# Will this change to a Trainium2 kernel pass its check?

The kernel runs 3 model parts in a row (vith, minicpm2, bitnet) on the 8 cores of one Trainium2 chip. It is written with Tile and Bass and kept as a source tree under src/, which a build step joins into one file. The check builds it, runs it in the instruction-level simulator with the race detector on, and compares the outputs with a reference. The source before the change passes.

## The change

~~~diff
--- a/src/common/banks.py
+++ b/src/common/banks.py
@@ -1,10 +1,11 @@
 PRODUCTS = (0, 1)
 WIDE = (0, 1, 3, 4)
+HIGH = (3, 4, 5, 6)
 SUM = 2
 LN_STAT = 7
 SCORES = (3, 4, 5)
 TURNS = (6, 7)
-B_QKV, B_OPROJ = 0, 3
+B_QKV, B_OPROJ = 0, 7
 B_ROPE = (0, 1)
 B_KEYS, B_ROWS, B_BACK = (2, 3), (4, 5), (6, 7)
 B_MIX = (7, 5)
--- a/src/schedule.py
+++ b/src/schedule.py
@@ -31,20 +31,20 @@
     weave(k, "m_tables", m_tables.turn(k))
     weave(k, "b_tables", b_tables.build(k))
     k.stage = "v_attn"
-    weave(k, "v_attn0", v_attention.run(k, V0), (stream.beside(14, 3), 0, 1))
+    weave(k, "v_attn0", v_attention.run(k, V0), (stream.beside(14, 3), 0, 1), (warm(k, 0, 6, 2), 0, 1))
     weave(k, "v_oproj0", v_oproj.run(k, V0))
     v_oproj.share(k, V0)
-    weave(k, "v_attn1", v_attention.run(k, V1))
+    weave(k, "v_attn1", v_attention.run(k, V1), (warm(k, 0, 6, 2), 0, 1))
     weave(k, "v_norm0", v_norms.second(k, V0), (v_oproj.run(k, V1, banks=banks.WIDE), 0, 1))
     v_norms.share(k, V0)
     v_oproj.share(k, V1)
-    weave(k, "b_keys", b_cache.turns(k, [(lo, min(60, lo + 8), 3 + i % 5, i % 2 == 0) for i, lo in enumerate(range(0, 60, 8))]), (m_mlp.clear(k), 4, 1))
+    weave(k, "b_keys", b_cache.turns(k, [(lo, min(60, lo + 8), (5, 6, 3, 4)[i % 4], i % 2 == 0) for i, lo in enumerate(range(0, 60, 8))]), (m_mlp.clear(k), 4, 1))
     k.stage = "v_mlp"
     weave(k, "v_up0", v_mlp.up(k, V0, banks=(0, 1, 3, 4, 5), lag=4), (v_norms.second(k, V1), 1, 1), (stream.beside(5), 0, 1))
     v_norms.share(k, V1)
     weave(k, "v_down0", v_mlp.down(k, V0), (stream.beside(1), 0, 1))
     v_oproj.share(k, V0)
-    weave(k, "v_up1", v_mlp.up(k, V1))
+    weave(k, "v_up1", v_mlp.up(k, V1, banks=banks.HIGH[:2]))
     weave(k, "v_down1", v_mlp.down(k, V1, every=5), (_v0_to_m(k), 1, 1), (stream.beside(3), 0, 1))
     m_norms.share(k, A)
     m_norms.share(k, B)
@@ -65,20 +65,20 @@
     m_oproj.share(k, A)
     weave(k, "m_firstc", _v1_to_m(k), (m_norms.keep_input(k, B), 3, 1))
     m_norms.share(k, C)
-    weave(k, "m_attnb01", m_attention.run(k, B, (0, 1)), (m_norms.second(k, A), 3, 1), (m_norms.keep_input(k, C), 1, 1))
+    weave(k, "m_attnb01", m_attention.run(k, B, (0, 1)), (m_norms.second(k, A), 3, 1), (m_norms.keep_input(k, C), 1, 1), (warm(k, 0, 6, 2), 0, 1))
     m_norms.share(k, A)
     weave(k, "v_rows1", v_output.turn(k, V1, banks.TURNS))
     v_output.store(k, V1)
     weave(k, "m_gatea", m_mlp.gate_up(k, A, every=12, lag=1), (m_attention.run(k, B, (2,)), 0, 1), (stream.beside(5), 0, 1))
     weave(k, "m_downa", m_mlp.down(k, A))
     m_oproj.share(k, A)
-    weave(k, "m_oprojb", m_oproj.run(k, B, banks=banks.WIDE))
+    weave(k, "m_oprojb", m_oproj.run(k, B, banks=banks.HIGH))
     m_oproj.share(k, B)
     weave(k, "m_qkvc", m_qkv.run(k, C))
     k.stage = "m_c"
-    weave(k, "b_first", _a_to_bitnet(k))
+    weave(k, "b_first", _a_to_bitnet(k), (warm(k, 0, 2, 2), 0, 1))
     b_norms.share(k)
-    weave(k, "m_attnc0", m_attention.run(k, C, (0,)), (m_output.turn(k, A, (1, 2)), 0, 1))
+    weave(k, "m_attnc0", m_attention.run(k, C, (0,)), (m_output.turn(k, A, (1, 2)), 0, 1), (warm(k, 0, 4, 2), 0, 1))
 def _a_to_bitnet(k):
     yield from m_output.finish(k, A)
     yield from b_norms.first(k, k.dve.count)
@@ -87,12 +87,12 @@
     weave(k, "b_qkv", b_qkv.run(k), (stream.beside(5, 3, "dve"), 0, 1), (b_norms.keep_input(k), 0, 1))
     b_qkv.share(k)
     b_norms.slices(k)
-    weave(k, "m_attnc1", m_attention.run(k, C, (1,)))
+    weave(k, "m_attnc1", m_attention.run(k, C, (1,)), (warm(k, 0, 4, 2), 0, 1))
     m_output.store(k, A)
-    weave(k, "b_rope", b_rope.run(k))
-    weave(k, "m_norm2b", m_norms.second(k, B))
+    weave(k, "b_rope", b_rope.run(k), (warm(k, 3, 2, 2), 0, 1))
+    weave(k, "m_norm2b", m_norms.second(k, B), (warm(k, 0, 2, 2), 0, 1))
     m_norms.share(k, B)
-    weave(k, "b_scores", b_scores.run(k, banks.B_KEYS, banks.B_ROWS, banks.B_BACK))
+    weave(k, "b_scores", b_scores.run(k, banks.B_KEYS, banks.B_ROWS, banks.B_BACK), (warm(k, 0, 2, 2), 0, 1))
     weave(k, "b_mix", b_mix.run(k))
     b_mix.share(k)
     k.stage = "b_oproj"
@@ -105,10 +105,11 @@
     weave(k, "m_downb", m_mlp.down(k, B, banks=banks.WIDE))
     m_oproj.share(k, B)
     k.stage = "b_mlp"
-    weave(k, "b_norm2", b_norms.second(k))
+    weave(k, "b_norm2", b_norms.second(k), (warm(k, 0, 2, 2), 0, 1))
     b_norms.share(k)
-    weave(k, "m_norm2c", m_norms.second(k, C))
+    weave(k, "m_norm2c", m_norms.second(k, C), (warm(k, 0, 2, 2), 0, 1))
     m_norms.share(k, C)
+    weave(k, "warm_b_gate", warm(k, 3, 1, 8))
     weave(k, "b_gate", b_mlp.gate(k), (stream.beside(8, 4, "dve"), 0, 1))
     weave(k, "m_finb", m_output.finish(k, B))
     weave(k, "b_up", b_mlp.up(k), (m_output.turn(k, B, (2, 7)), 1, 1))
~~~

## Review

The change adds warm calls and moves B_OPROJ from 3 to 7. Where are warm and B_OPROJ defined and used?

~~~text
$ grep -rnE 'warm|B_OPROJ|banks\.[A-Z]+' src
src/minicpm2/output.py:13:    yield from residual.add(k, k.sb[f"m_x{n}"][:, t, :], rs, banks.SUM, scale=DAMP, copy16=k.sb[f"m_y{n}"][:, t, :], keep=False)
src/minicpm2/norms.py:23:    x_at, _ = yield from residual.add(k, x, sb[f"m_rs{n}"][:], banks.SUM, scale=DAMP)
src/schedule.py:3:from src.common.matmul import warm
src/schedule.py:26:    weave(k, "warm_start", warm(k, 3, 1, 8))
src/schedule.py:38:    weave(k, "v_norm0", v_norms.second(k, V0), (v_oproj.run(k, V1, banks=banks.WIDE), 0, 1))
src/schedule.py:61:    weave(k, "m_qkva", warm(k, 3, 1, 8), (m_qkv.run(k, A), 0, 1), (m_norms.keep_input(k, A), 0, 1))
src/schedule.py:70:    weave(k, "v_rows1", v_output.turn(k, V1, banks.TURNS))
src/schedule.py:75:    weave(k, "m_oprojb", m_oproj.run(k, B, banks=banks.WIDE))
src/schedule.py:95:    weave(k, "b_scores", b_scores.run(k, banks.B_KEYS, banks.B_ROWS, banks.B_BACK))
src/schedule.py:100:    weave(k, "m_oprojc", m_oproj.run(k, C, banks=banks.WIDE))
src/schedule.py:105:    weave(k, "m_downb", m_mlp.down(k, B, banks=banks.WIDE))
src/schedule.py:128:        weave(k, f"m_rowsc{first}", m_output.turn(k, C, banks.TURNS, half=first))
src/common/norm.py:30:    mean = k.bank(banks.LN_STAT, 128, n)
src/common/norm.py:40:    k.finish(pe=[banks.LN_STAT, "ones", *k.named(x16)], dve=[banks.LN_STAT, f"nm_xg_{tag}", *k.named(x, gain)], act=[f"nm_sq_{tag}", f"nm_xg_{tag}"])
src/common/norm.py:66:    bank = banks.SUM if bias is None else banks.LN_STAT
src/common/banks.py:7:B_QKV, B_OPROJ = 0, 3
src/common/attention.py:6:    return (*banks.SCORES[: len(units)], *banks.TURNS[: len(units)])
src/common/attention.py:20:        scored[u] = k.pe.mark(unit.score(k.bank(banks.SCORES[u % 3], unit.rows, unit.keys)))
src/common/attention.py:23:        ps = k.bank(banks.SCORES[u % 3], unit.rows, unit.keys)
src/common/attention.py:40:        ps = k.bank16(banks.TURNS[u % 2], 128, len(unit.starts) * unit.rows)
src/common/attention.py:46:        src = k.bank16(banks.TURNS[u % 2], 128, len(unit.starts) * unit.rows).rearrange("p (c n) -> p c n", n=unit.rows)
src/common/attention.py:53:        free[u % 2] = mixes[u](banks.TURNS[u % 2])
src/common/matmul.py:25:def warm(k, bank, steps, count):
src/vith/output.py:8:    yield from residual.add(k, k.sb[f"v_x{n}"][:], k.sb[f"v_rs{n}"][:], banks.SUM, copy16=k.sb[f"v_y{n}"][:], keep=False)
src/vith/norms.py:20:    x_at, x16_at = yield from residual.add(k, x, sb[f"v_rs{n}"][:], banks.SUM, copy16=x16)
src/bitnet/oproj.py:4:from src.common.banks import B_OPROJ
src/bitnet/oproj.py:11:    ps = k.bank(B_OPROJ, SEQS, OUT_COLS)
src/bitnet/oproj.py:17:    k.finish(pe=[B_OPROJ, "b_ht", "b_wo"], dve=[B_OPROJ, "b_ht", "b_hall", "b_xs", "b_x1s"], act=[B_OPROJ, "b_ht", "b_hall", "b_y"])
~~~

The grep showed warm at src/common/matmul.py line 25, existing uses at src/schedule.py lines 26 and 61, and B_OPROJ in src/bitnet/oproj.py. How does warm address its bank, and does it wait on or finish anything?

~~~text
$ cat -n src/common/matmul.py | sed -n '1,70p'
1	from src.common.section import wait
2	def pipeline(k, groups, banks, take, every=None, lag=0):
3	    assert lag < len(banks)
4	    pe, free, filled, issued = k.nc.tensor, {}, [], 0
5	    def evacuate():
6	        g, ps, count = filled.pop(0)
7	        free[banks[g % len(banks)]] = take(g, ps, count)
8	    for g, (rows, cols, products) in enumerate(groups):
9	        bank = banks[g % len(banks)]
10	        if bank in free:
11	            wait(pe, *free[bank])
12	        ps = k.bank(bank, rows, cols * len(products))
13	        for i, steps in enumerate(products):
14	            for s, (lhsT, rhs) in enumerate(steps):
15	                mm = pe.matmul(ps[:, i * cols : (i + 1) * cols], lhsT=lhsT, rhs=rhs, start=s == 0, stop=s == len(steps) - 1)
16	                issued += 1
17	                if every and issued % every == 0 and (s < len(steps) - 1 or i < len(products) - 1):
18	                    yield
19	        filled.append((g, ps, k.pe.mark(mm)))
20	        if len(filled) > lag:
21	            evacuate()
22	        yield
23	    while filled:
24	        evacuate()
25	def warm(k, bank, steps, count):
26	    for step in range(steps):
27	        for _ in range(count):
28	            mm = k.nc.tensor.matmul(k.bank(bank, 128, 512), lhsT=k.sb["ident"][:], rhs=k.sb["filler"][:], start=True, stop=True)
29	        k.pe.mark(mm)
30	        if step == steps - 1:
31	            k.finish(pe=[bank, "ident", "filler"])
32	        yield
~~~

The diff shows that the calls that the change edits lie in src/schedule.py. Which weaves run beside the new warms up to b_first?

~~~text
$ cat -n src/schedule.py | sed -n '1,80p'
1	from src.bitnet import cache as b_cache, down as b_down, mix as b_mix, mlp as b_mlp, norms as b_norms, oproj as b_oproj, qkv as b_qkv, rope as b_rope, scores as b_scores, tables as b_tables
2	from src.common import banks, consts, vectors
3	from src.common.matmul import warm
4	from src.common.parts import A, B, C, V0, V1
5	from src.common.section import weave
6	from src.minicpm2 import attention as m_attention, mlp as m_mlp, norms as m_norms, oproj as m_oproj, output as m_output, qkv as m_qkv, tables as m_tables
7	from src.vith import attention as v_attention, embed, mlp as v_mlp, norms as v_norms, oproj as v_oproj, output as v_output, qkv as v_qkv
8	STAGES = ["start", "v_qkv", "v_attn", "v_mlp", "m_ab", "m_c", "b_attn", "b_oproj", "b_mlp", "tail", "end"]
9	def _start(k, stream):
10	    embed.load(k)
11	    embed.load_vectors(k)
12	    weave(k, "vectors_clear", vectors.clear(k))
13	    consts.build(k)
14	    stream.now(3)
15	    vectors.load(k)
16	    weave(k, "embed", embed.turn(k))
17	    for half in (V0, V1):
18	        weave(k, f"v_first{half.name}", v_norms.first(k, half))
19	        v_norms.share(k, half)
20	    m_tables.load(k, k.nc.sync)
21	    b_tables.load(k, k.nc.sync)
22	    m_tables.build(k)
23	    weave(k, "vectors", vectors.turn(k, 3))
24	    for half in (V0, V1):
25	        weave(k, f"v_bias{half.name}", v_norms.add_bias(k, half, "vith_b_o"))
26	    weave(k, "warm_start", warm(k, 3, 1, 8))
27	def _vith(k, stream):
28	    k.stage = "v_qkv"
29	    weave(k, "v_qkv0", v_qkv.run(k, V0), (stream.beside(6), 0, 1))
30	    weave(k, "v_qkv1", v_qkv.run(k, V1), (stream.beside(6), 0, 1))
31	    weave(k, "m_tables", m_tables.turn(k))
32	    weave(k, "b_tables", b_tables.build(k))
33	    k.stage = "v_attn"
34	    weave(k, "v_attn0", v_attention.run(k, V0), (stream.beside(14, 3), 0, 1))
35	    weave(k, "v_oproj0", v_oproj.run(k, V0))
36	    v_oproj.share(k, V0)
37	    weave(k, "v_attn1", v_attention.run(k, V1))
38	    weave(k, "v_norm0", v_norms.second(k, V0), (v_oproj.run(k, V1, banks=banks.WIDE), 0, 1))
39	    v_norms.share(k, V0)
40	    v_oproj.share(k, V1)
41	    weave(k, "b_keys", b_cache.turns(k, [(lo, min(60, lo + 8), 3 + i % 5, i % 2 == 0) for i, lo in enumerate(range(0, 60, 8))]), (m_mlp.clear(k), 4, 1))
42	    k.stage = "v_mlp"
43	    weave(k, "v_up0", v_mlp.up(k, V0, banks=(0, 1, 3, 4, 5), lag=4), (v_norms.second(k, V1), 1, 1), (stream.beside(5), 0, 1))
44	    v_norms.share(k, V1)
45	    weave(k, "v_down0", v_mlp.down(k, V0), (stream.beside(1), 0, 1))
46	    v_oproj.share(k, V0)
47	    weave(k, "v_up1", v_mlp.up(k, V1))
48	    weave(k, "v_down1", v_mlp.down(k, V1, every=5), (_v0_to_m(k), 1, 1), (stream.beside(3), 0, 1))
49	    m_norms.share(k, A)
50	    m_norms.share(k, B)
51	    v_oproj.share(k, V1)
52	def _v0_to_m(k):
53	    yield from v_output.finish(k, V0)
54	    for part in (A, B):
55	        yield from m_norms.first(k, part, k.dve.count)
56	def _v1_to_m(k):
57	    yield from v_output.finish(k, V1)
58	    yield from m_norms.first(k, C, k.dve.count)
59	def _minicpm2(k, stream):
60	    k.stage = "m_ab"
61	    weave(k, "m_qkva", warm(k, 3, 1, 8), (m_qkv.run(k, A), 0, 1), (m_norms.keep_input(k, A), 0, 1))
62	    weave(k, "m_attna", m_attention.run(k, A), (m_qkv.run(k, B), 0, 1), (stream.beside(8, 2), 0, 1), (v_output.turn(k, V0, (2, 2)), 0, 1))
63	    v_output.store(k, V0)
64	    weave(k, "m_oproja", m_oproj.run(k, A))
65	    m_oproj.share(k, A)
66	    weave(k, "m_firstc", _v1_to_m(k), (m_norms.keep_input(k, B), 3, 1))
67	    m_norms.share(k, C)
68	    weave(k, "m_attnb01", m_attention.run(k, B, (0, 1)), (m_norms.second(k, A), 3, 1), (m_norms.keep_input(k, C), 1, 1))
69	    m_norms.share(k, A)
70	    weave(k, "v_rows1", v_output.turn(k, V1, banks.TURNS))
71	    v_output.store(k, V1)
72	    weave(k, "m_gatea", m_mlp.gate_up(k, A, every=12, lag=1), (m_attention.run(k, B, (2,)), 0, 1), (stream.beside(5), 0, 1))
73	    weave(k, "m_downa", m_mlp.down(k, A))
74	    m_oproj.share(k, A)
75	    weave(k, "m_oprojb", m_oproj.run(k, B, banks=banks.WIDE))
76	    m_oproj.share(k, B)
77	    weave(k, "m_qkvc", m_qkv.run(k, C))
78	    k.stage = "m_c"
79	    weave(k, "b_first", _a_to_bitnet(k))
80	    b_norms.share(k)
~~~

Lines 25 to 32 of matmul.py show warm issuing products from ident and filler without a wait of its own, and finish only on the last step. The schedule, printed to line 80, shows the neighbours of the new warms up to b_first. How does weave begin a section, with which semaphores, and what does it hand over as done?

~~~text
$ cat -n src/common/section.py | sed -n '1,80p'
1	from contextlib import contextmanager
2	SETS = 3
3	class Line:
4	    def __init__(self, tc, name):
5	        self.sem, self.count = tc.alloc_semaphore(name), 0
6	    def mark(self, inst):
7	        inst.then_inc(self.sem, 1)
8	        self.count += 1
9	        return self.count
10	def wait(engine, line, count):
11	    if count:
12	        engine.wait_ge(line.sem, count)
13	class Lines:
14	    def __init__(self, tc):
15	        self.sets = [{n: Line(tc, f"{n}{i}") for n in ("pe", "act", "dve", "pool")} for i in range(SETS)]
16	        self.turn = 0
17	    def next(self):
18	        self.turn += 1
19	        lines = self.sets[self.turn % SETS]
20	        for line in lines.values():
21	            line.count = 0
22	        return lines
23	@contextmanager
24	def section(k, name):
25	    lines = k.lines.next()
26	    k.pe, k.act, k.dve, k.pool = (lines[n] for n in ("pe", "act", "dve", "pool"))
27	    k.done = {}
28	    with k.tc.tile_critical(name=name, done=k.done):
29	        yield
30	        for line in lines.values():
31	            if line.count:
32	                k.done.setdefault((line.sem, line.count), [])
33	def weave(k, name, main, *others):
34	    with section(k, name):
35	        for i, _ in enumerate(main):
36	            for stage, first, every in others:
37	                if i >= first and (i - first) % every == 0:
38	                    next(stage, None)
39	        for stage, _, _ in others:
40	            for _ in stage:
41	                pass
~~~

The schedule passes new banks to v_mlp.up for V1; the bank list in its finish is not printed. Does vith mlp finish the banks it was given, and what lag applies?

~~~text
$ cat -n src/vith/mlp.py | sed -n '1,50p'
1	from src.common import partial
2	from src.common.banks import PRODUCTS
3	from src.common.hw import FN, LN_EXP
4	from src.common.matmul import pipeline
5	from src.common.section import wait
6	from src.common.vectors import column
7	from src.vith.config import HID_TILES, TILES
8	def up(k, part, lo=0, hi=HID_TILES, banks=PRODUCTS, lag=0):
9	    nc, sb, n = k.nc, k.sb, part.name
10	    h = sb[f"v_hall{n}"][:].rearrange("p r (t n) -> p r t n", n=part.width)
11	    b0 = column("vith_b_up").start
12	    groups = [(128, part.count, [[(sb["v_wup"][:, t, m * 128 : (m + 1) * 128], h[:, :, t, :]) for t in range(TILES)]]) for m in range(lo, hi)]
13	    def take(g, ps, v):
14	        m = lo + g
15	        if g == 0:
16	            nc.scalar.preload_act_table_set("gelu_apprx_tanh_and_others")
17	        wait(nc.scalar, k.pe, v)
18	        return k.act, k.act.mark(nc.scalar.activation(sb[f"v_hid{n}"][:, m, :], ps, FN.Gelu_apprx_tanh, bias=sb["vec"][:, b0 + m : b0 + m + 1]))
19	    yield from pipeline(k, groups, banks, take, lag=lag)
20	    nc.scalar.preload_act_table_set(LN_EXP)
21	    k.finish(pe=[*banks, "v_wup", f"v_hall{n}"], act=[*banks, "vec", f"v_hid{n}"])
22	def down(k, part, every=None):
23	    sb, n = k.sb, part.name
24	    yield from partial.project(
25	        k, part, sb[f"v_part{n}"][:], range(TILES),
26	        lambda s, m: sb["v_wdown"][:, s, m * 128 : (m + 1) * 128], lambda s: sb[f"v_hid{n}"][:, s, :],
27	        HID_TILES, PRODUCTS, ["v_wdown", f"v_hid{n}"], every,
28	    )
~~~

The change rotates the b_keys banks over four numbers instead of five. How does b_cache.turns guard reuse of a bank, and which banks does its finish name?

~~~text
$ cat -n src/bitnet/cache.py | sed -n '1,60p'
1	from src.common.section import wait
2	def turns(k, jobs):
3	    nc, free = k.nc, {}
4	    for lo, hi, bank, by_act in jobs:
5	        engine, copy, line = (nc.scalar, nc.scalar.copy, k.act) if by_act else (nc.vector, nc.vector.tensor_copy, k.dve)
6	        if bank in free:
7	            wait(nc.tensor, *free[bank])
8	        ps = k.bank16(bank, 128, (hi - lo) * 128)
9	        for c in range(hi - lo):
10	            tr = nc.tensor.transpose(ps[:, c * 128 : (c + 1) * 128], k.sb["b_kraw"][:, lo + c, :], k.sb["ident"][:])
11	        wait(engine, k.pe, k.pe.mark(tr))
12	        free[bank] = line, line.mark(copy(k.sb["b_kt"][:, lo:hi, :].rearrange("p c s -> p (c s)"), ps))
13	        k.finish(pe=[bank, "b_kraw", "ident"], **{"act" if by_act else "dve": [bank, "b_kt"]})
14	        yield
~~~

Lines 2 to 14 of cache.py wait on the last reader of a bank before reuse, whatever the period. The grep on banks showed attention.py with SCORES and TURNS and a mixes callback. The schedule adds warm on bank 0 beside m_attention for heads of B and C. Which banks do the mixes use and finish?

~~~text
$ cat -n src/minicpm2/attention.py | sed -n '1,55p'
1	from src.common import attention
2	from src.common.section import wait
3	from src.minicpm2.config import DIM, HEADS, PART_TILES, TILE_SIZES, TILE_STARTS
4	def _operands(sb, j):
5	    if j == 0:
6	        return sb["m_q01"][0:64, :], sb["m_kq"][0:64, :]
7	    return (sb["m_q01"] if j == 1 else sb["m_kq"])[64:128, :], sb["m_k2"][64:128, :]
8	def _score(k, j, at, rows):
9	    sb, pe, end = k.sb, k.nc.tensor, at + rows
10	    q, key = _operands(sb, j)
11	    def go(ps):
12	        pe.matmul(ps, lhsT=q[:, at:end], rhs=key[:, 0:end], start=True, stop=False)
13	        return pe.matmul(ps[:, at:end], lhsT=sb["ident"][0:rows, 0:rows], rhs=sb["causal"][0:rows, 0:rows], start=False, stop=True)
14	    return go
15	def _mix(k, part, j):
16	    sb, nc, n = k.sb, k.nc, part.name
17	    row = 64 if j == 1 else 0
18	    def go(bank):
19	        ps = k.bank(bank, DIM, part.count, row0=row)
20	        last = PART_TILES[n][-1]
21	        for c in range(last + 1):
22	            rows, lo = TILE_SIZES[c], max(0, TILE_STARTS[c] - part.first)
23	            mm = nc.tensor.matmul(ps[:, lo:], lhsT=sb["m_v"][0:rows, c, :], rhs=sb[f"m_pt{n}"][0:rows, j, c, lo:], start=c == 0, stop=c == last)
24	        wait(nc.vector, k.pe, k.pe.mark(mm))
25	        return k.dve, k.dve.mark(nc.vector.tensor_copy(sb[f"m_mix{2 if j == 2 else '01'}{n}"][row : row + DIM, :], ps))
26	    return go
27	def run(k, part, heads=range(HEADS)):
28	    sb, n = k.sb, part.name
29	    units, mixes = [], {}
30	    for j in heads:
31	        for i in PART_TILES[n]:
32	            at, rows = TILE_STARTS[i], TILE_SIZES[i]
33	            store = sb[f"m_pt{n}"][:, j, 0 : i + 1, at - part.first : at - part.first + rows]
34	            units.append(attention.Unit(rows, at + rows, _score(k, j, at, rows), TILE_STARTS[0 : i + 1], store))
35	        mixes[len(units) - 1] = _mix(k, part, j)
36	    if 2 in heads:
37	        k.dve.mark(k.nc.vector.memset(sb[f"m_mix2{n}"][64:128, :], 0.0))
38	    yield from attention.run(k, units, sb["m_p"], sb["m_stat"], mixes, by_act=lambda u: u % 2 == 0)
39	    banks, names = attention.used_banks(units), [f"m_pt{n}", "m_p", "m_stat"]
40	    k.finish(
41	        pe=[*banks, *names, *(["m_q01"] if set(heads) - {2} else []), *(["m_kq"] if set(heads) - {1} else []), *(["m_k2"] if set(heads) - {0} else []), "m_v", "ident", "causal"],
42	        act=[*banks, *names],
43	        dve=[*banks, *names, *[f"m_mix{m}{n}" for m in ("01", "2") if set(heads) & ({0, 1} if m == "01" else {2})]],
44	    )
45	    yield
~~~

The change edits the bank constants, of which only the diff lines and line 7 are printed. What do B_GATE, B_UP, B_HID, B_DOWN and B_MIX hold, and do any meet the new bank of B_OPROJ?

~~~text
$ cat -n src/common/banks.py | sed -n '1,20p'
1	PRODUCTS = (0, 1)
2	WIDE = (0, 1, 3, 4)
3	SUM = 2
4	LN_STAT = 7
5	SCORES = (3, 4, 5)
6	TURNS = (6, 7)
7	B_QKV, B_OPROJ = 0, 3
8	B_ROPE = (0, 1)
9	B_KEYS, B_ROWS, B_BACK = (2, 3), (4, 5), (6, 7)
10	B_MIX = (7, 5)
11	B_GATE, B_UP, B_HID = 4, 5, 6
12	B_DOWN = 7
~~~

Banks lines 7 to 12 put B_MIX at 7 and 5 and B_DOWN at 7. The section lines 2 to 31 show three rotating sets of semaphores and a done dictionary given to tile_critical. What do the docs say about done?

~~~text
$ grep -rnE 'tile_critical|done=|\bdone\b' docs
(library or docs, not printed)
~~~

The docs search pointed to 02-tile.md lines 135 to 160 on done. Do sections sharing a semaphore need anything that an inserted section could break?

~~~text
$ cat -n docs/trainium-docs/programming-models/02-tile.md | sed -n '116,168p'
(library or docs, not printed)
~~~

The docs said that, for a semaphore listed in done=, an increment made by this core is held back until the count of the section before is complete. Warm on bank 0 now follows m_qkv of C in b_first. Which engines read banks 0 and 1, and are they finished?

~~~text
$ cat -n src/minicpm2/qkv.py | sed -n '1,75p'
1	from src.common.hw import ALU
2	from src.common.section import wait
3	from src.minicpm2.config import DIM, PART_TILES, TILES, TILE_SIZES, TILE_STARTS
4	OUT = ("m_q01", "m_kq")
5	def _product(k, part, bank, rows, lo):
6	    h = k.sb[f"m_hall{part.name}"][:].rearrange("p r (t n) -> p r t n", n=part.width)
7	    ps = k.bank(bank, rows, part.count)
8	    for t in range(TILES):
9	        mm = k.nc.tensor.matmul(ps, lhsT=k.sb["m_wqkv"][:, t, lo : lo + rows], rhs=h[:, :, t, :], start=t == 0, stop=t == TILES - 1)
10	    return ps, k.pe.mark(mm)
11	def _first_term(k, part, i, ps, v):
12	    nc, sb, n = k.nc, k.sb, part.count
13	    wait(nc.scalar, k.pe, v)
14	    raw = k.act.mark(nc.scalar.copy(sb["m_raw"][:, i, 0:n], ps))
15	    wait(nc.vector, k.act, raw)
16	    t1 = k.dve.mark(nc.vector.scalar_tensor_tensor(sb["m_t1"][:, i, 0:n], ps, sb["m_scale"][:, i : i + 1], sb["m_cos"][:, part.cols], op0=ALU.mult, op1=ALU.mult))
17	    return raw, t1
18	def _cross_term(k, part, i, bank, raw):
19	    nc, sb, n = k.nc, k.sb, part.count
20	    ps = k.bank(bank, 128, n)
21	    wait(nc.tensor, k.act, raw)
22	    v = k.pe.mark(nc.tensor.matmul(ps, lhsT=sb["m_turn"][:], rhs=sb["m_raw"][:, i, 0:n], start=True, stop=True))
23	    wait(nc.vector, k.pe, v)
24	    v = k.dve.mark(nc.vector.scalar_tensor_tensor(sb["m_t2"][:, i, 0:n], ps, sb["m_scale"][:, i : i + 1], sb["m_sin"][:, part.cols], op0=ALU.mult, op1=ALU.mult))
25	    wait(nc.vector, k.dve, v)
26	    return k.dve.mark(nc.vector.tensor_tensor(sb[OUT[i]][:, part.cols], sb["m_t1"][:, i, 0:n], sb["m_t2"][:, i, 0:n], op=ALU.add))
27	def _turn_values(k, part, bank, copied):
28	    nc, sb = k.nc, k.sb
29	    tiles = PART_TILES[part.name]
30	    rows = TILE_SIZES[tiles[0]]
31	    ps = k.bank16(bank, rows, len(tiles) * DIM)
32	    wait(nc.tensor, k.act, copied)
33	    for i, c in enumerate(tiles):
34	        tr = nc.tensor.transpose(ps[:, i * DIM : (i + 1) * DIM], sb["m_vt"][:, TILE_STARTS[c] : TILE_STARTS[c] + rows], sb["ident"][0:DIM, 0:DIM])
35	    wait(nc.vector, k.pe, k.pe.mark(tr))
36	    k.dve.mark(nc.vector.tensor_copy(sb["m_v"][0:rows, tiles[0] : tiles[-1] + 1, :], ps.rearrange("p (c d) -> p c d", d=DIM)))
37	def run(k, part):
38	    nc, sb = k.nc, k.sb
39	    ps1, v = _product(k, part, 0, 128, 128)
40	    raw1, cos1 = _first_term(k, part, 1, ps1, v)
41	    yield
42	    ps0, v = _product(k, part, 1, 128, 0)
43	    raw0, cos0 = _first_term(k, part, 0, ps0, v)
44	    yield
45	    wait(nc.tensor, k.dve, cos1)
46	    turned1 = _cross_term(k, part, 1, 0, raw1)
47	    wait(nc.tensor, k.dve, cos0)
48	    psv, v = _product(k, part, 1, DIM, 256)
49	    wait(nc.scalar, k.pe, v)
50	    copied = k.act.mark(nc.scalar.copy(sb["m_vt"][:, part.cols], psv))
51	    yield
52	    wait(nc.tensor, k.dve, turned1)
53	    turned0 = _cross_term(k, part, 0, 0, raw0)
54	    wait(nc.tensor, k.act, copied)
55	    ps = k.bank(1, 128, part.count)
56	    v = k.pe.mark(nc.tensor.matmul(ps, lhsT=sb["swap"][0:64, :], rhs=sb["m_kq"][0:64, part.cols], start=True, stop=True))
57	    wait(nc.scalar, k.pe, v)
58	    k.act.mark(nc.scalar.copy(sb["m_k2"][64:128, part.cols], ps[64:128, :]))
59	    yield
60	    wait(nc.tensor, k.dve, turned0)
61	    _turn_values(k, part, 0, copied)
62	    k.finish(
63	        pe=[0, 1, f"m_hall{part.name}", "m_wqkv", "m_turn", "m_raw", "m_kq", "m_vt", "swap", "ident"],
64	        act=[0, 1, "m_raw", "m_vt", "m_k2"],
65	        dve=[0, 1, "m_t1", "m_t2", "m_q01", "m_kq", "m_v", "m_cos", "m_sin", "m_scale"],
66	    )
67	    yield
~~~

Lines 62 to 66 of m_qkv finish banks 0 and 1 for pe, act and dve. Warm on bank 0 in v_attn0 follows m_tables. Which engines read bank 0 in that stage?

~~~text
$ cat -n src/minicpm2/tables.py | sed -n '14,40p'
14	    scale = k.sb["m_scale"]
15	    g.memset(scale[:], SCALE)
16	    g.affine_select(out=scale[:, 1:2], in_=scale[:, 1:2], compare_op=ALU.is_ge, fill=1.0, base=-64, pattern=[[0, 1]], channel_multiplier=1)
17	def turn(k):
18	    nc, trig = k.nc, k.sb["m_trig"]
19	    for c in range(2):
20	        v = k.dve.mark(nc.vector.tensor_copy(trig[:, c, :, 32:64], trig[:, c, :, 0:32]))
21	        wait(nc.vector, k.dve, v)
22	        v = k.dve.mark(nc.vector.tensor_copy(trig[:, c, :, 64:128], trig[:, c, :, 0:64]))
23	        wait(nc.tensor, k.dve, v)
24	        ps = k.bank16(c, 128, 512)
25	        for i in range(4):
26	            tr = nc.tensor.transpose(ps[:, i * 128 : (i + 1) * 128], trig[:, c, i, :], k.sb["ident"][:])
27	        wait(nc.scalar, k.pe, k.pe.mark(tr))
28	        k.act.mark(nc.scalar.copy(k.sb[("m_cos", "m_sin")[c]][:], ps))
29	    k.dve.mark(nc.vector.memset(k.sb["m_p"][:], 0.0))
30	    k.finish(pe=[0, 1, "m_trig", "ident"], dve=["m_trig", "m_p"], act=[0, 1, "m_cos", "m_sin"])
31	    yield
~~~

In tables.py lines 26 to 30, pe writes banks 0 and 1 and act reads them, and both are finished, so the missing dve entry is right. This leaves open residual.py, m_norms.second, and the body of m_mlp.

## Verdict

1. The change adds warm products on bank 0 or 3, moves b_oproj to bank 7, and rotates banks in b_keys, v_up1 and m_oprojb. Warm only writes its bank; matmul.py line 31 finishes it.
2. Shared bank inside a section: attention uses 3 to 7 (banks.py 5 and 6), scores 2 to 7, rope 0 and 1 beside warm on 3, the norms stages SUM and LN_STAT by the grep, m_output.turn 1 and 2. No overlap with warm was found; m_norms.second is judged from its SUM line, with the rest unread.
3. Bank reuse between sections: by 02-tile.md, with done= later code that depends on how the body used a listed tile is made to wait for the value listed for it. Earlier users of bank 0 list their readers: tables 30, m_qkv 62 to 66. Attention lists its banks for pe, act and dve, covering bank 3 before b_rope.
4. Rotated banks: cache.py 6 and 7 and matmul.py 10 and 11 wait for the last reader; vith mlp 21 finishes the given banks. b_oproj line 17 lists bank 7 for pe, dve and act.
5. Counts: warm adds pe marks in program order; the printed waits on PE use returned marks.
6. Semaphore rotation through warm_b_gate weighs most: section.py 17 to 22 rotate the sets and reset their counts; by 02-tile.md, for a semaphore listed in done=, a wait_ge in the body is raised by what had been counted at entry, and an increment made by this core is held back until the count of the section before is complete, so it likely holds.
7. Left open with low weight: residual.py and the body of m_mlp.

Forecast: passes.

## The check

~~~text
tile_stack_vith_minicpm2_bitnet.py: 50 modules, 1720 lines
Relative error of output 0 in the simulator: 3.357e-03
Relative error of output 1 in the simulator: 3.805e-03
Relative error of output 2 in the simulator: 6.495e-03
1 passed
~~~

## What the pass rests on

The check passed with relative errors up to 6.495e-03 on output 2, so the kernel holds, yet the pass does not say which choice carries it. The bank of warm is the choice that nothing inside a section guards. Does warm on bank 3, which attention scores use, fail in v_attn1?

Warm issues its products without any wait inside the section, so its safety beside a main stage rests on a bank that the stage leaves alone. In v_attn1, bank 0 is outside SCORES and TURNS. Moved to bank 3, the first warm step lands on PE after score(0) and score(1), while peak(0) reads bank 3 on DVE for the maximum and on ACT for the exponential. Nothing makes PE wait for those readers before warm, so a write and a read of bank 3 should be unordered.

~~~diff
--- a/src/schedule.py
+++ b/src/schedule.py
@@ -34,7 +34,7 @@
     weave(k, "v_attn0", v_attention.run(k, V0), (stream.beside(14, 3), 0, 1), (warm(k, 0, 6, 2), 0, 1))
     weave(k, "v_oproj0", v_oproj.run(k, V0))
     v_oproj.share(k, V0)
-    weave(k, "v_attn1", v_attention.run(k, V1), (warm(k, 0, 6, 2), 0, 1))
+    weave(k, "v_attn1", v_attention.run(k, V1), (warm(k, 3, 6, 2), 0, 1))
     weave(k, "v_norm0", v_norms.second(k, V0), (v_oproj.run(k, V1, banks=banks.WIDE), 0, 1))
     v_norms.share(k, V0)
     v_oproj.share(k, V1)
~~~

Likely a data race: the build should succeed, then the simulator's race detector should raise RaceCondition on PSUM bank 3 in v_attn1, between a PE matmul of warm and the DVE or ACT read of unit 0.

~~~text
tile_stack_vith_minicpm2_bitnet.py: 50 modules, 1720 lines
E   concourse.bass_interp.WorkerRaceCondition: Worker process crashed during simulation: 1 (exit code 1), 2 (exit code 1), 3 (exit code 1), 4 (exit code 1), 5 (exit code 1), 6 (exit code 1), 7 (exit code 1), 8 (exit code 1)
E   Worker 1 raised bass_rust.PsumBankConflict: PSUM bank conflict (core 0): DVE READ(bank3) and the earlier PE WRITE(bank3) both use PSUM bank 3, partitions 0-31, and nothing orders them: the earlier instruction is PE instruction #271 and engine DVE is only synchronized with PE instructions through #266. Two engines may not access one 2048-byte PSUM bank within the same 32-partition quadrant at the same time, reads included and whether or not their bytes overlap (here partitions 0-127 on PE and 0-127 on DVE): the bank is one single-ported RAM per partition and the hardware does not arbitrate. On trn2 the NEFF runs to completion and NRT reports TRAINIUM_NC_ERROR_TYPE_PSUM_COLLISION (NRT_EXEC_COMPLETED_WITH_ERR, code 1004), a colliding read can return corrupted data and a colliding Activation or DVE write is mostly dropped; measured for every pairing of a PE write, an Activation read or write and a DVE read or write in one block, clean across quadrants and across banks. Order the two with a semaphore wait, or put them on different banks. (neuron-cc's scheduler fences such pairs, in a 
E   Prior Instruction I-938 :  PE Matmult out=[dt.float32@bank3_set:[[512, 128], [1, 512]]] in=[dt.bfloat16@timed_kernel/filler_99_set:[[512, 128], [1, 512]], dt.bfloat16@timed_kernel/ident_94_set:[[128, 128], [1, 128]]] start_tensor_calc=True stop_tensor_calc=True tile_size=(128, 128) tile_position=(0, 0)  layer=timed_kernel
E   Current Instruction I-928 : DVE TensorReduce wait:S[dve0]>=12 out=[dt.float32@timed_kernel/v_stat_137_set:[[32, 128], [1, 1]]] in=[dt.float32@bank3_set:[[512, 128], [1, 512]]] op=AluOpType.max axis=AxisListType.X negate=True  update:S[dve0]++1 layer=timed_kernel
E   Prior WRITE AP: PhysicalAccessPattern(ap=[[512, 128], [1, 512]], offset=0, dtype=dt.float32, dynamic_ap_info=None, memref='bank3', memsetref='bank3_set', shape_register=None, bass_ap=None)
E   Current READ AP: PhysicalAccessPattern(ap=[[512, 128], [1, 512]], offset=0, dtype=dt.float32, dynamic_ap_info=None, memref='bank3', memsetref='bank3_set', shape_register=None, bass_ap=None)
E   Prior Instruction Traceback:
E     File "test_sim_stack_vith_minicpm2_bitnet.py", line 1161, in test_tile_stack_vith_minicpm2_bitnet
E       _rtest()
E     File "test_sim_stack_vith_minicpm2_bitnet.py", line 867, in test_tile_stack_vith_minicpm2_bitnet
E       _ret = tile_stack_vith_minicpm2_bitnet_kernel(tc, ins, outs)
E     File "src/main.py:20, in tile_stack_vith_minicpm2_bitnet_kernel
E       schedule__run(k, common_stream__Stream(k, vith_plan__LOADS + bitnet_plan__KEYS + minicpm2_plan__LOADS + bitnet_plan__LOADS, schedule__STAGES))
E     File "src/schedule.py:134, in schedule__run
E       schedule___vith(k, stream)
E     File "src/schedule.py:37, in schedule___vith
E       common_section__weave(k, "v_attn1", vith_attention__run(k, common_parts__V1), (common_matmul__warm(k, 3, 6, 2), 0, 1))
E     File "src/common/section.py:38, in common_section__weave
E       next(stage, None)
E     File "src/common/matmul.py:28, in common_matmul__warm
E       mm = k.nc.tensor.matmul(k.bank(bank, 128, 512), lhsT=k.sb["ident"][:], rhs=k.sb["filler"][:], start=True, stop=True)
E   Current Instruction Traceback:
E     File "test_sim_stack_vith_minicpm2_bitnet.py", line 1161, in test_tile_stack_vith_minicpm2_bitnet
E       _rtest()
E     File "test_sim_stack_vith_minicpm2_bitnet.py", line 867, in test_tile_stack_vith_minicpm2_bitnet
E       _ret = tile_stack_vith_minicpm2_bitnet_kernel(tc, ins, outs)
E     File "src/main.py:20, in tile_stack_vith_minicpm2_bitnet_kernel
E       schedule__run(k, common_stream__Stream(k, vith_plan__LOADS + bitnet_plan__KEYS + minicpm2_plan__LOADS + bitnet_plan__LOADS, schedule__STAGES))
E     File "src/schedule.py:134, in schedule__run
E       schedule___vith(k, stream)
E     File "src/schedule.py:37, in schedule___vith
E       common_section__weave(k, "v_attn1", vith_attention__run(k, common_parts__V1), (common_matmul__warm(k, 3, 6, 2), 0, 1))
E     File "src/common/section.py:35, in common_section__weave
E       for i, _ in enumerate(main):
E     File "src/vith/attention.py:23, in vith_attention__run
E       yield from common_attention__run(k, units, sb["v_p"], sb["v_stat"], {1: mix(0), 3: mix(1)}, by_act=lambda u: u % 2 == 0)
E     File "src/common/attention.py:59, in common_attention__run
E       peak(step)
E     File "src/common/attention.py:25, in peak
E       peaked[u] = k.dve.mark(dve.reduce_max(st[:, 0:1], ps, axis=common_hw__X, negate=True))
E   (The other workers' errors are in this exception's `raised`, and on stderr.)
1 failed
~~~

## Why

In src/common/matmul.py, warm issues its PE products without a wait of its own. In v_attn1 the passing change puts them on bank 0, while src/common/attention.py uses SCORES and TURNS, banks 3 to 7. With that warm moved to bank 3, worker 1 raised PsumBankConflict: a PE write by warm and the DVE read in peak, with nothing ordering them. That run isolates the bank of this one warm; the other warms, the rotated banks, the finish lists and the move of B_OPROJ were not isolated.

In these runs warm held on a bank that the stage beside it left alone, bank 3 beside m_qkv on banks 0 and 1 and bank 0 beside v_attn1, and failed on bank 3 beside v_attn1, whose scores use it.

Read before the verdict: src/common/matmul.py:1-70, src/schedule.py:1-80, src/common/section.py:1-80, src/vith/mlp.py:1-50, src/bitnet/cache.py:1-60, src/minicpm2/attention.py:1-55, src/common/banks.py:1-20, docs/trainium-docs/programming-models/02-tile.md:116-168, src/minicpm2/qkv.py:1-75, src/minicpm2/tables.py:14-40.
